# Will this change to a Trainium2 kernel pass its check?

The kernel runs 3 model parts in a row (nemotron, olmoe, olmo) on the 8 cores of one Trainium2 chip. It is written with Tile and Bass and kept as a source tree under src/, which a build step joins into one file. The check builds it, runs it in the instruction-level simulator with the race detector on, and compares the outputs with a reference. The source before the change passes.

## The change

~~~diff
--- a/src/olmo/config.py
+++ b/src/olmo/config.py
@@ -23,8 +23,7 @@
 NEG = -(2.0**100)
 ROW = NL // 2 + 2
 ROWS2 = 64 + B
-EARLY_KEYS = 7
-EARLY_VALUES = 6
+EARLY_VALUES = 10
 KEYS_AHEAD = 5
 PIECE = 1024
 WARM = {"a": 28, "b": 27, "z": 12, "y": 3}
--- a/src/olmo/plan.py
+++ b/src/olmo/plan.py
@@ -4,13 +4,13 @@
 SPANS = {
     "const": Span(0, 16384, ("olmoe.second_ups",)),
     "qkv": Span(16384, 24576, ("olmoe.second_ups", "olmoe.second_gates")),
-    "keys": Span(40960, 49152, ("olmoe.second_gates", "olmoe.team", "olmoe.full", "olmoe.tail", "olmoe.early_down")),
-    "values": Span(104192, 49152, ("olmoe.down",)),
+    "keys": Span(40960, 49152, ("olmoe.second_gates", "olmoe.team", "olmoe.over_every", "olmoe.tail", "olmoe.early_down")),
+    "values": Span(104192, 49152, ("olmoe.full",)),
     "x": Span(186624, 8192, ("olmoe.inbox", "olmoe.x")),
     "xn": Span(90112, 4096, ("olmoe.early_down",)),
     "work": Span(94208, 9984, ("olmoe.early_down",)),
     "more_work": Span(184000, 2304, ("olmoe.inbox",)),
-    "keys_t": Span(153344, 24576, ("olmoe.down", "olmoe.gathered", "olmoe.y")),
+    "keys_t": Span(153344, 20480, ("olmoe.down", "olmoe.gathered")),
     "outbox": Span(177920, 6080, ("olmoe.results", "olmoe.inbox")),
     "inbox": Span(194816, 12352, ("olmoe.const", "olmoe.hidden")),
     "weights": Span(186624, 7616, ("x",)),
--- a/src/olmo/schedule.py
+++ b/src/olmo/schedule.py
@@ -7,7 +7,7 @@
 from src.common.stream import short
 from src.olmo import attention, constants, mlp, oproj, out, qkv, weights
 from src.olmo.config import (
-    B, D, DC, EARLY_KEYS, FH, HC, EARLY_VALUES, KEYS_AHEAD, NG, NJ, NL, NR, NT, ROW, ROWS2,
+    B, D, DC, FH, HC, EARLY_VALUES, KEYS_AHEAD, NG, NJ, NL, NR, NT, ROW, ROWS2,
 )
 def boxes(L):
     nc = L.nc
@@ -35,33 +35,34 @@
     L.cache = {"k_past": {}, "v_past": {}}
     L.cache_areas = {"k_past": L.area("keys"), "v_past": L.area("values")}
     w_q, *w_k_v = weights.qkv_loads(L)
-    keys = weights.cache_loads(L, "k_past", range(EARLY_KEYS))
+    keys = weights.cache_loads(L, "k_past", range(NG))
     values = weights.cache_loads(L, "v_past", range(EARLY_VALUES))
     loads = [w_q, *keys[:KEYS_AHEAD], *w_k_v, *keys[KEYS_AHEAD:], *values]
     L.stream.issue("olmo_first", [weights.row_loads(L), *short(loads)])
 def second_loads(L):
-    keys, values = ("k_past", range(EARLY_KEYS, NG)), ("v_past", range(EARLY_VALUES, NG))
-    L.stream.issue("olmo_cache", weights.cache_loads(L, *keys) + weights.cache_loads(L, *values))
-def attend(L, halves, between):
-    L.exchange.open(5, boxes(L))
+    L.stream.issue("olmo_cache", weights.cache_loads(L, "v_past", range(EARLY_VALUES, NG)))
+def attend(L, halves, rest):
+    L.exchange.open(5 + rest.slots, boxes(L) + rest.outs)
     L.nc.scalar.preload_act_table_set(LN_EXP)
     constants.build_rotation(L)
     kt = {g: attention.keys_transpose(L, g) for g in range(KEYS_AHEAD)}
     constants.add_x(L, halves)
     constants.transpose_x(L)
-    between()
     qkv.project_qk(L)
     L.exchange.share(L.ss)
-    qkv.project_v(L)
     qkv.rotate_qk(L)
     attention.open_scores(L)
+    qkv.project_v(L)
+    rest.send()
+    qkv.finish_qk(L)
+    attention.scores(L, 0, kt)
     for g in range(KEYS_AHEAD, NG):
         kt[g] = attention.keys_transpose(L, g)
-        if g == KEYS_AHEAD:
-            qkv.finish_qk(L)
-            attention.scores(L, 0, kt)
         if g == 2 * NT:
             attention.scores(L, 1, kt)
+            rest.add()
+            second_loads(L)
+            rest.store()
     attention.scores(L, NR - 1, kt)
     L.stream.issue("olmo_gate_up", weights.w_o_gate_up_loads(L))
     attention.softmax(L)
--- a/src/olmoe/finish.py
+++ b/src/olmoe/finish.py
@@ -1,9 +1,25 @@
 from src.common.base import ALU, BF16
+from src.common.constants import clear
 from src.common.exchange import Piece
 from src.common.handover import store_on_rank0
 from src.olmoe.config import DT, T, TEAM
 def hand_over(L, rows):
     rows.give((rows.tile[:], L.y[0 : rows.tile.shape[0], :]))
+class Rest:
+    def __init__(self, L):
+        self.L = L
+        area = L.area("full")
+        L.full = [[area.tile([T, DT], BF16, f"full{t}{m}") for m in range(TEAM)] for t in range(2)]
+        self.outs = [t for team in L.full for t in team]
+        for t in self.outs:
+            clear(L.nc.gpsimd, t[:])
+        self.slots = TEAM
+    def send(self):
+        collect(self.L)
+    def add(self):
+        add_halves(self.L)
+    def store(self):
+        store(self.L)
 def collect(L):
     pieces = []
     for m in range(TEAM):
--- a/src/olmoe/plan.py
+++ b/src/olmoe/plan.py
@@ -27,7 +27,7 @@
     "down": Span(104192, 49152, ("first_gates", "first_ups")),
     "tail": Span(83712, 2048, ("qkvo",)),
     "y": Span(173824, 1024, ("junk",)),
-    "full": Span(75520, 8192, ("over_every",)),
+    "full": Span(145152, 8192, ("down",)),
     "results": Span(177920, 4096, ("nemotron.late",)),
 }
 BANKS = {"psum": (0, 1, 2, 3, 4), "idle": 5, "y": (6, 7), "over_y": 6}
--- a/src/olmoe/schedule.py
+++ b/src/olmoe/schedule.py
@@ -1,10 +1,9 @@
 from src.common.base import BF16, F32
-from src.common.constants import clear
 from src.common.exchange import Box
 from src.common.handover import Handover
 from src.common.stream import short
 from src.olmoe import attention, constants, experts, finish, outproj, overflow, routing, weights
-from src.olmoe.config import BARRIER, D, DC, DT, EARLY_DOWN, EARLY_GATES, EARLY_UPS, F, T, TEAM, XT
+from src.olmoe.config import BARRIER, D, DC, EARLY_DOWN, EARLY_GATES, EARLY_UPS, F, T, TEAM, XT
 from src.olmoe.down import down
 def receive(L):
     return Handover(L.exchange, L.area("x"), [T, D], "x")
@@ -64,12 +63,7 @@
 def multiply_experts(L, rows):
     overflow.overflow(L)
     L.hid_all = L.area("team").tile([128, TEAM, F], BF16, "hid_all")
-    area = L.area("full")
-    L.full = [[area.tile([T, DT], BF16, f"full{t}{m}") for m in range(TEAM)] for t in range(2)]
-    halves = [t for team in L.full for t in team]
-    for t in halves:
-        clear(L.nc.gpsimd, t[:])
-    L.exchange.open(2 + TEAM, [L.hid_all, rows.tile, *halves], barrier=BARRIER)
+    L.exchange.open(2, [L.hid_all, rows.tile], barrier=BARRIER)
     experts.gather_tokens(L)
     experts.token_rms(L)
     experts.gate_up_half(L, 0, wait=lambda: None)
@@ -82,6 +76,6 @@
     down(L)
 def finish_layer(L, rows):
     finish.hand_over(L, rows)
-    finish.collect(L)
     L.exchange.close()
+    return finish.Rest(L)
 
--- a/src/schedule.py
+++ b/src/schedule.py
@@ -3,7 +3,6 @@
 from src.nemotron.plan import Nemotron
 from src.olmo import schedule as olmo
 from src.olmo.plan import Olmo
-from src.olmoe import finish as olmoe_finish
 from src.olmoe import schedule as olmoe
 from src.olmoe.plan import Olmoe
 def run(program):
@@ -25,12 +24,8 @@
     olmoe.multiply_experts(second, rows)
     olmo.prepare(third)
     olmo.first_loads(third)
-    olmoe.finish_layer(second, rows)
-    def rank0_result():
-        olmoe_finish.add_halves(second)
-        olmo.second_loads(third)
-        olmoe_finish.store(second)
-    olmo.attend(third, rows, rank0_result)
+    rest = olmoe.finish_layer(second, rows)
+    olmo.attend(third, rows, rest)
     olmo.project_out(third)
     olmo.multiply_mlp(third)
     olmo.finish_layer(third)
~~~

## Review

The diff moves the exchange of the olmoe halves out of finish_layer into olmo.attend, moves the area full, shortens keys_t and changes what keys and values lie over. This look asks what attend in src/olmo/schedule.py does before the change, and in what order.

~~~text
$ cat -n src/olmo/schedule.py | sed -n '1,80p'
1	from src.common.arena import Slots
2	from src.common.base import BF16, CORES, F32
3	from src.common.constants import LN_EXP, SILU
4	from src.common.exchange import Box
5	from src.common.handover import Handover
6	from src.common.order import settle_sends
7	from src.common.stream import short
8	from src.olmo import attention, constants, mlp, oproj, out, qkv, weights
9	from src.olmo.config import (
10	    B, D, DC, EARLY_KEYS, FH, HC, EARLY_VALUES, KEYS_AHEAD, NG, NJ, NL, NR, NT, ROW, ROWS2,
11	)
12	def boxes(L):
13	    nc = L.nc
14	    L.v_dram = nc.dram_tensor("v_new_rows", [B, NL], BF16)
15	    L.ss = Box("ss", [1, 2 * B], F32, L.const, L.const, stacked=True)
16	    L.a = Box("a", [B, NL], BF16, L.outbox, L.inbox)
17	    L.b = Box("b", [B, ROW], F32, L.outbox, L.inbox)
18	    L.hid = [L.more_work.tile([B, HC], BF16, f"hid{k}") for k in range(2)]
19	    L.hidt = [L.work.tile([128, FH, B], BF16, f"hidt{k}") for k in range(2)]
20	    L.z_mine = L.outbox.tile([B, D], BF16, "z_mine")
21	    L.z_all = L.inbox.tile([B, CORES, NL], BF16, "z_all")
22	    L.d_mine = L.outbox.tile([B, ROW], F32, "d_mine")
23	    L.d_all = L.const.tile([ROWS2, 4, ROW], F32, "d_all")
24	    nc.gpsimd.memset(L.d_all[:], 0.0)
25	    L.ss_m = L.const.tile([ROWS2, 1], F32, "ss_m")
26	    nc.gpsimd.memset(L.ss_m[:], 1.0)
27	    L.junk = [L.const.tile([B, 128], BF16, f"junk{n}") for n in range(2)]
28	    L.keys_t = Slots(L.area("keys_t"), [128, NJ, 128], BF16)
29	    return [L.ss.every, L.a.every, L.b.every, L.z_all, L.d_all]
30	def receive(L):
31	    return Handover(L.exchange, L.area("x"), [B, CORES, 2 * D // CORES], "x_halves")
32	def prepare(L):
33	    constants.build_attention_constants(L)
34	def first_loads(L):
35	    L.cache = {"k_past": {}, "v_past": {}}
36	    L.cache_areas = {"k_past": L.area("keys"), "v_past": L.area("values")}
37	    w_q, *w_k_v = weights.qkv_loads(L)
38	    keys = weights.cache_loads(L, "k_past", range(EARLY_KEYS))
39	    values = weights.cache_loads(L, "v_past", range(EARLY_VALUES))
40	    loads = [w_q, *keys[:KEYS_AHEAD], *w_k_v, *keys[KEYS_AHEAD:], *values]
41	    L.stream.issue("olmo_first", [weights.row_loads(L), *short(loads)])
42	def second_loads(L):
43	    keys, values = ("k_past", range(EARLY_KEYS, NG)), ("v_past", range(EARLY_VALUES, NG))
44	    L.stream.issue("olmo_cache", weights.cache_loads(L, *keys) + weights.cache_loads(L, *values))
45	def attend(L, halves, between):
46	    L.exchange.open(5, boxes(L))
47	    L.nc.scalar.preload_act_table_set(LN_EXP)
48	    constants.build_rotation(L)
49	    kt = {g: attention.keys_transpose(L, g) for g in range(KEYS_AHEAD)}
50	    constants.add_x(L, halves)
51	    constants.transpose_x(L)
52	    between()
53	    qkv.project_qk(L)
54	    L.exchange.share(L.ss)
55	    qkv.project_v(L)
56	    qkv.rotate_qk(L)
57	    attention.open_scores(L)
58	    for g in range(KEYS_AHEAD, NG):
59	        kt[g] = attention.keys_transpose(L, g)
60	        if g == KEYS_AHEAD:
61	            qkv.finish_qk(L)
62	            attention.scores(L, 0, kt)
63	        if g == 2 * NT:
64	            attention.scores(L, 1, kt)
65	    attention.scores(L, NR - 1, kt)
66	    L.stream.issue("olmo_gate_up", weights.w_o_gate_up_loads(L))
67	    attention.softmax(L)
68	    attention.transpose_weights(L)
69	    for g in range(NG):
70	        attention.weighted_values(L, g)
71	        if g == 3:
72	            attention.denominators(L)
73	    L.stream.issue("olmo_down", weights.down_loads(L))
74	    attention.mix_to_rows(L)
75	def project_out(L):
76	    L.exchange.share(L.a)
77	    constants.build_gains(L)
78	    L.keep_warm("a")
79	    oproj.output_projection(L)
80	    L.exchange.share(L.b)
~~~

boxes, which attend calls at line 46, makes keys_t a Slots area at line 28; attend transposes five groups at line 49 and group 5 at line 59 before scores 0 at line 62. The diff cuts keys_t from 24576 to 20480 bytes. This look asks what values NJ, NG, NT, NR and B have in src/olmo/config.py.

~~~text
$ cat -n src/olmo/config.py | sed -n '1,45p'
1	from src.common.base import BY_COLUMN, BY_ENTRY, BY_ROW, EIGHT_WAY
2	B = 48
3	D = 2048
4	DC = D // 128
5	HL = 2
6	HD = 128
7	S = 256
8	NL = HL * HD
9	FL = 1024
10	FB = FL // 128
11	FH = FB // 2
12	HC = FL // 2
13	PAIRS = B * HL
14	GP = 8
15	NG = PAIRS // GP
16	SG = 128 // GP
17	NJ = S // SG
18	NJ1 = NJ + 1
19	EPS = 1e-06
20	SCALE = 0.088388348
21	NT = 4
22	NR = NG // NT
23	NEG = -(2.0**100)
24	ROW = NL // 2 + 2
25	ROWS2 = 64 + B
26	EARLY_KEYS = 7
27	EARLY_VALUES = 6
28	KEYS_AHEAD = 5
29	PIECE = 1024
30	WARM = {"a": 28, "b": 27, "z": 12, "y": 3}
31	SHARDS = {name: BY_COLUMN for name in ("w_q", "w_k", "w_v", "w_o", "w_gate", "w_up")}
32	SHARDS |= {name: BY_ENTRY for name in ("g_qn", "g_kn", "g_a2", "g_m2")}
33	SHARDS |= {"w_down": BY_ROW, "k_past": (None, EIGHT_WAY, None, None), "v_past": (None, EIGHT_WAY, None, None)}
~~~

Line 1 of src/olmo/schedule.py imports Slots from src/common/arena.py. This look asks how Slots deals out and reuses its slots, and how an Area places a tile.

~~~text
$ cat -n src/common/arena.py | sed -n '1,80p'
1	from contextlib import contextmanager
2	from typing import NamedTuple
3	from concourse import mybir
4	from src.common.base import F32
5	TOP = 210944
6	BANKS = 8
7	BANK = 2048
8	class Span(NamedTuple):
9	    start: int
10	    size: int
11	    over: tuple = ()
12	    @property
13	    def end(self):
14	        return self.start + self.size
15	class Plan(NamedTuple):
16	    spans: dict
17	    banks: dict
18	def width(shape, dtype):
19	    n = mybir.dt.size(dtype)
20	    for k in shape[1:]:
21	        n *= k
22	    return -(-n // 32) * 32
23	def merge(constants, **layers):
24	    full = lambda layer, name: name if "." in name else f"{layer}.{name}"
25	    spans = {
26	        full(layer, name): span._replace(over=tuple(full(layer, one) for one in span.over))
27	        for layer, (spans, _) in layers.items()
28	        for name, span in spans.items()
29	    }
30	    banks = {full(layer, name): bank for layer, (_, banks) in layers.items() for name, bank in banks.items()}
31	    return Plan(spans | {"constants": constants}, banks)
32	def check(plan):
33	    names = list(plan.spans)
34	    for k, name in enumerate(names):
35	        span, before, todo = plan.spans[name], set(), [*plan.spans[name].over]
36	        while todo:
37	            one = todo.pop()
38	            assert one in names[:k], f"{name} lies over {one}, which the plan does not list ahead of it"
39	            if one not in before:
40	                before.add(one)
41	                todo += plan.spans[one].over
42	        assert span.end <= TOP, f"{name} ends {span.end - TOP} bytes above SBUF"
43	        for other in names[:k]:
44	            shared = min(span.end, plan.spans[other].end) - max(span.start, plan.spans[other].start)
45	            assert shared <= 0 or other in before, f"{name} and {other} share {shared} bytes"
46	    for name, banks in plan.banks.items():
47	        every = [banks] if isinstance(banks, int) else [*banks.values()] if isinstance(banks, dict) else banks
48	        assert all(bank in range(BANKS) for bank in every), f"{name} is in a bank that PSUM does not have"
49	class Area:
50	    def __init__(self, sbuf, name, span):
51	        self.sbuf, self.name, self.span, self.next = sbuf, name, span, 0
52	    def tile(self, shape, dtype, name, at=None):
53	        place = self.next if at is None else at
54	        end = place + width(shape, dtype)
55	        if at is None:
56	            self.next = end
57	        assert end <= self.span.size, f"{self.name} is {end - self.span.size} bytes too small for {name}"
58	        return self.sbuf.tile(shape, dtype, name=name, offset=self.span.start + place)
59	class Slots:
60	    def __init__(self, area, shape, dtype):
61	        self.area, self.shape, self.dtype, self.turn = area, shape, dtype, 0
62	        self.count = area.span.size // width(shape, dtype)
63	    def tile(self, name):
64	        at = self.turn % self.count * width(self.shape, self.dtype)
65	        self.turn += 1
66	        return self.area.tile(self.shape, self.dtype, name, at=at)
67	class Ring:
68	    def __init__(self, arena, name):
69	        self.arena, self.name, self.turn = arena, name, 0
70	    def next(self):
71	        self.turn += 1
72	        return (self.turn - 1) % len(self.arena.plan.banks[self.name])
73	    def tile(self, shape, dtype, name="ps"):
74	        return self.arena.bank(self.name, self.next(), dtype, shape, name)
75	class Arena:
76	    def __init__(self, sbuf, psum, plan):
77	        check(plan)
78	        self.sbuf, self.psum, self.plan = sbuf, psum, plan
79	    def area(self, name):
80	        return Area(self.sbuf, name, self.plan.spans[name])
~~~

Printed constants give NG 12 and slots of 16 x 128 x 2 = 4096 bytes, so five slots remain; Slots reuses them by turn. The open hazards are slot reuse, remote writes into full, and counts. This look, from the diff hunk, asks what collect, add_halves and store in src/olmoe/finish.py read and write.

~~~text
$ cat -n src/olmoe/finish.py | sed -n '1,60p'
1	from src.common.base import ALU, BF16
2	from src.common.exchange import Piece
3	from src.common.handover import store_on_rank0
4	from src.olmoe.config import DT, T, TEAM
5	def hand_over(L, rows):
6	    rows.give((rows.tile[:], L.y[0 : rows.tile.shape[0], :]))
7	def collect(L):
8	    pieces = []
9	    for m in range(TEAM):
10	        senders = (m, m + TEAM) if m else (TEAM,)
11	        whole = [L.full[r // TEAM][m][:] for r in senders]
12	        pieces.append(Piece(lambda r: L.full[r // TEAM][r % TEAM], L.y, whole, senders))
13	    L.exchange.to_rank0(pieces, by_port=True)
14	def add_halves(L):
15	    area = L.area("results")
16	    L.result = [area.tile([T, DT], BF16, f"res{m}") for m in range(TEAM)]
17	    for m, res in enumerate(L.result):
18	        mine = L.full[0][m] if m else L.y
19	        L.nc.vector.tensor_tensor(out=res[:], in0=mine[:], in1=L.full[1][m][:], op=ALU.add)
20	def store(L):
21	    store_on_rank0(L.tc, [(L.out[:, DT * m : DT * (m + 1)], res[:]) for m, res in enumerate(L.result)])
~~~

The diff changes the open(2 + TEAM, ...) of the expert phase to open(2, ...) and widens the open in attend. This look asks how src/common/exchange.py, imported at line 4 of src/olmo/schedule.py, counts slots, assigns semaphores, and orders open, sends and close.

~~~text
$ cat -n src/common/exchange.py | sed -n '1,80p'
1	from contextlib import ExitStack, contextmanager
2	from typing import Callable, NamedTuple
3	import concourse.bass as bass
4	from src.common.base import CORES, EVERYONE
5	from src.common.matmul import product
6	from src.common.order import no_wait_for
7	from src.common.routes import ALL_ENGINES, PORTS, address, arms, engines, port_rows
8	TO_SLOTS = "R p f -> S p R f"
9	STACKED = {2: "R p f -> S (R p) f", 3: "R p a f -> S (R p) a f"}
10	SLICES = "R p S f -> S p R f"
11	ROW_SLICES = "R (S a) f -> S (R a) f"
12	class Piece(NamedTuple):
13	    place: Callable
14	    mine: object
15	    whole: list
16	    senders: tuple = tuple(range(1, CORES))
17	class Box:
18	    def __init__(self, name, shape, dtype, outbox, inbox, stacked=False):
19	        rows, *rest = shape
20	        self.mine = outbox.tile(shape, dtype, f"{name}_mine")
21	        whole = [CORES * rows, *rest] if stacked else [rows, CORES, *rest]
22	        self.every = inbox.tile(whole, dtype, f"{name}_every")
23	        self.pattern = STACKED[len(shape)] if stacked else TO_SLOTS
24	class Exchange:
25	    def __init__(self, tc):
26	        self.tc = tc
27	        self.cc, self.slots = None, []
28	        self.sends = {}
29	    def open(self, slots, outs, barrier=None):
30	        shared = [t[:] for t in outs]
31	        self.stack = ExitStack()
32	        self.cc = self.stack.enter_context(
33	            self.tc.collective(replica_groups=EVERYONE, shared_outs=shared, sems=slots, stream=barrier)
34	        )
35	        self.slots = list(self.cc.sems)
36	    def close(self):
37	        assert not self.slots, f"{len(self.slots)} slots too many"
38	        self.stack.close()
39	    @contextmanager
40	    def block(self, *args, **kwargs):
41	        self.open(*args, **kwargs)
42	        yield self
43	        self.close()
44	    def slot(self):
45	        return self.slots.pop(0)
46	    def _broadcast(self, dst, src, slot, **pattern):
47	        inc = self.cc.remote_dma_broadcast_einops(dst, src, remote_sem=slot, **pattern)
48	        self.sends.setdefault(dst.tensor.name, []).append(self.cc.last_trigger)
49	        return inc
50	    def share(self, box):
51	        self.gather((box.every[:], box.mine[:]), pattern=box.pattern)
52	    def gather(self, *pairs, pattern=TO_SLOTS):
53	        slot = self.slot()
54	        total = sum([self._broadcast(dst, src, slot, repeat=pattern) for dst, src in pairs])
55	        self.cc.wait_inc(slot, total, acquire=[dst for dst, _ in pairs])
56	    def scatter(self, *pairs, pattern=SLICES):
57	        for _ in self.scatter_by_steps(*pairs, pattern=pattern):
58	            pass
59	    def scatter_by_steps(self, *pairs, pattern=SLICES):
60	        slot, total = self.slot(), 0
61	        for dst, src in pairs:
62	            total += self._broadcast(dst, src, slot, rearrange=pattern)
63	            yield
64	        self.cc.wait_inc(slot, total, acquire=[dst for dst, _ in pairs])
65	    def to_rank0(self, pieces, using=ALL_ENGINES, by_port=False, sent=None, last=False):
66	        slots = [self.slot() for _ in pieces]
67	        if sent:
68	            sent.pieces += len(pieces)
69	        for arm, me in arms(self.tc):
70	            for piece, slot in zip(pieces, slots):
71	                if me in piece.senders and by_port:
72	                    self._send_by_port(arm, me, piece, slot)
73	                elif me in piece.senders:
74	                    self._send(arm, me, piece, slot, using, sent)
75	            if me == 0:
76	                for piece, slot in zip(pieces, slots):
77	                    total = sum((engines(arm, r, 0) & using).bit_count() for r in piece.senders)
78	                    self.cc.wait_inc(slot, total, acquire=piece.whole)
79	            elif last:
80	                ends = sent.pieces * (engines(arm, me, 0) & using).bit_count()
~~~

The slots are popped in order, so ss takes the first and collect the next TEAM; collect reads L.y, now inside attend. y lies at 173824, which the shortened keys_t frees. This look asks, over the printed plan spans, which areas share bytes with y, full and results, and what each lies over.

~~~text
$ grep -rnE 'Span\(|BANKS|^    "|^(TEAM|T|DT|BARRIER)\b.*=' src/olmo/plan.py
5:    "const": Span(0, 16384, ("olmoe.second_ups",)),
6:    "qkv": Span(16384, 24576, ("olmoe.second_ups", "olmoe.second_gates")),
7:    "keys": Span(40960, 49152, ("olmoe.second_gates", "olmoe.team", "olmoe.full", "olmoe.tail", "olmoe.early_down")),
8:    "values": Span(104192, 49152, ("olmoe.down",)),
9:    "x": Span(186624, 8192, ("olmoe.inbox", "olmoe.x")),
10:    "xn": Span(90112, 4096, ("olmoe.early_down",)),
11:    "work": Span(94208, 9984, ("olmoe.early_down",)),
12:    "more_work": Span(184000, 2304, ("olmoe.inbox",)),
13:    "keys_t": Span(153344, 24576, ("olmoe.down", "olmoe.gathered", "olmoe.y")),
14:    "outbox": Span(177920, 6080, ("olmoe.results", "olmoe.inbox")),
15:    "inbox": Span(194816, 12352, ("olmoe.const", "olmoe.hidden")),
16:    "weights": Span(186624, 7616, ("x",)),
17:    "w_o": Span(16384, 8192, ("qkv",)),
18:    "gates": Span(40960, 32768, ("keys",)),
19:    "ups": Span(73728, 16384, ("keys",)),
20:    "late_ups": Span(24576, 16384, ("qkv",)),
21:    "down": Span(104192, 32768, ("values",)),
22:    "result": Span(136960, 6144, ("values",)),
23:    "silu": Span(143104, 4096, ("values",)),
25:BANKS = {"flips": (0, 1, 2), "psum": (3, 4, 5, 6, 7)}
~~~

The diff hunk of src/olmoe/plan.py moves full over down. This look asks for every olmoe span with its over list, so that the overlap assertion printed at src/common/arena.py line 45 can be worked for full, y and the olmo areas.

~~~text
$ cat -n src/olmoe/plan.py | sed -n '1,70p'
1	from src.common.arena import Span
2	from src.common.layer import Layer
3	from src.olmoe.config import WARM
4	SPANS = {
5	    "const": Span(194816, 5504, ("nemotron.attention",)),
6	    "seeds": Span(200320, 2048, ("nemotron.attention",)),
7	    "rows": Span(202368, 4096),
8	    "qkvo": Span(71424, 32768, ("nemotron.up",)),
9	    "first_gates": Span(104192, 32768, ("nemotron.up", "nemotron.down")),
10	    "first_ups": Span(136960, 32768, ("nemotron.down",)),
11	    "x": Span(190720, 4096, ("nemotron.mid", "nemotron.attention")),
12	    "inbox": Span(182016, 8704, ("nemotron.keep", "nemotron.mid", "nemotron.attention")),
13	    "xt": Span(169728, 8192, ("nemotron.down",)),
14	    "attention": Span(16384, 19168, ("nemotron.x2", "nemotron.h2", "nemotron.rows2")),
15	    "partial": Span(169728, 8192, ("xt",)),
16	    "second_gates": Span(36640, 32768, ("nemotron.rows2", "nemotron.hidden", "nemotron.sums")),
17	    "second_ups": Span(0, 32768, ("attention", "nemotron.results")),
18	    "early_down": Span(85760, 16384, ("qkvo",)),
19	    "over_team": Span(71424, 4096, ("qkvo",)),
20	    "over_every": Span(75520, 8192, ("qkvo",)),
21	    "over_x": Span(169728, 8192, ("partial",)),
22	    "over_work": Span(200320, 4160, ("seeds", "rows")),
23	    "team": Span(71424, 4096, ("over_team",)),
24	    "gathered": Span(169728, 4096, ("over_x",)),
25	    "junk": Span(173824, 4096, ("over_x",)),
26	    "hidden": Span(200320, 7168, ("over_work", "nemotron.more_late")),
27	    "down": Span(104192, 49152, ("first_gates", "first_ups")),
28	    "tail": Span(83712, 2048, ("qkvo",)),
29	    "y": Span(173824, 1024, ("junk",)),
30	    "full": Span(75520, 8192, ("over_every",)),
31	    "results": Span(177920, 4096, ("nemotron.late",)),
32	}
33	BANKS = {"psum": (0, 1, 2, 3, 4), "idle": 5, "y": (6, 7), "over_y": 6}
34	class Olmoe(Layer):
35	    name = "olmoe"
36	    areas = ("const", "attention", "inbox", "hidden")
37	    rings = ("psum",)
38	    idle_matmuls = WARM
39	    def __init__(self, program, out):
40	        super().__init__(program, out)
41	        self.pid_act = self.nc.scalar.partition_id()
~~~

The printed spans show y at 173824 to 174848 now clear of keys_t, which ends at 153344 + 20480 = 173824, and full inside down and values. This look asks who uses the outbox, flips, psum, cache and keys_t names across src/olmo, to find conflicts in the reordered steps.

~~~text
$ grep -rnE '^def |flips|outbox|cache|v_dram|keys_t|\.psum|L\.junk|order|no_wait' src/olmo
src/olmo/schedule.py:6:from src.common.order import settle_sends
src/olmo/schedule.py:12:def boxes(L):
src/olmo/schedule.py:14:    L.v_dram = nc.dram_tensor("v_new_rows", [B, NL], BF16)
src/olmo/schedule.py:16:    L.a = Box("a", [B, NL], BF16, L.outbox, L.inbox)
src/olmo/schedule.py:17:    L.b = Box("b", [B, ROW], F32, L.outbox, L.inbox)
src/olmo/schedule.py:20:    L.z_mine = L.outbox.tile([B, D], BF16, "z_mine")
src/olmo/schedule.py:22:    L.d_mine = L.outbox.tile([B, ROW], F32, "d_mine")
src/olmo/schedule.py:27:    L.junk = [L.const.tile([B, 128], BF16, f"junk{n}") for n in range(2)]
src/olmo/schedule.py:28:    L.keys_t = Slots(L.area("keys_t"), [128, NJ, 128], BF16)
src/olmo/schedule.py:30:def receive(L):
src/olmo/schedule.py:32:def prepare(L):
src/olmo/schedule.py:34:def first_loads(L):
src/olmo/schedule.py:35:    L.cache = {"k_past": {}, "v_past": {}}
src/olmo/schedule.py:36:    L.cache_areas = {"k_past": L.area("keys"), "v_past": L.area("values")}
src/olmo/schedule.py:38:    keys = weights.cache_loads(L, "k_past", range(EARLY_KEYS))
src/olmo/schedule.py:39:    values = weights.cache_loads(L, "v_past", range(EARLY_VALUES))
src/olmo/schedule.py:42:def second_loads(L):
src/olmo/schedule.py:44:    L.stream.issue("olmo_cache", weights.cache_loads(L, *keys) + weights.cache_loads(L, *values))
src/olmo/schedule.py:45:def attend(L, halves, between):
src/olmo/schedule.py:49:    kt = {g: attention.keys_transpose(L, g) for g in range(KEYS_AHEAD)}
src/olmo/schedule.py:59:        kt[g] = attention.keys_transpose(L, g)
src/olmo/schedule.py:75:def project_out(L):
src/olmo/schedule.py:85:def multiply_mlp(L):
src/olmo/schedule.py:103:def finish_layer(L):
src/olmo/mlp.py:6:def gate_up(L, half, chunks):
src/olmo/mlp.py:8:        L.ps_gu = [L.psum.tile([128, HC], F32, "ps_gu") for _ in range(2)]
src/olmo/mlp.py:14:def silu_product(L, half):
src/olmo/mlp.py:20:def transpose_hidden(L, half):
src/olmo/mlp.py:21:    ps = L.flips.tile([128, FH, B], BF16)
src/olmo/mlp.py:23:def down_block(L, half, f, q):
src/olmo/mlp.py:29:def down(L, blocks):
src/olmo/mlp.py:31:        L.ps_z = [[L.psum.tile([128, 512], F32, "ps_z") for _ in range(2)] for _ in range(2)]
src/olmo/mlp.py:35:def finish_down(L):
src/olmo/mlp.py:44:def sum_partials(L):
src/olmo/mlp.py:46:    tiles = [L.psum.tile([128, 128], F32, "ps_sum") for _ in range(2)]
src/olmo/mlp.py:51:        (on.packed, 2): [L.d_mine, L.gains, *L.junk, *tiles],
src/olmo/mlp.py:64:            square = nc.scalar.activation(L.junk[n][:], ps[n], ACT.Square, accum_out=total)
src/olmo/constants.py:7:def build_gains(L):
src/olmo/constants.py:8:    ps = L.psum.tile([B, 2, NL], F32, "ps_gain")
src/olmo/constants.py:14:def build_rotation(L):
(99 lines in all)
~~~

The listing was cut at 40 lines but shows psum ring draws in src/olmo/mlp.py; the banks of that ring are 3 to 7. The diff moves project_v behind open_scores. This look asks which banks and tiles project_qk, project_v, rotate_qk and finish_qk draw.

~~~text
$ cat -n src/olmo/qkv.py | sed -n '1,80p'
1	from src.common.base import ACT, ALU, BF16, CORES, F32, over_last
2	from src.common.matmul import chain
3	from src.common.norms import inverse_sqrt
4	from src.olmo.config import B, D, DC, GP, HD, HL, NG, NL, NR, NT, SG
5	def project_qk(L):
6	    nc, work = L.nc, L.work
7	    L.ps_qk = L.psum.tile([128, 2 * HL, B], F32, "ps_qk")
8	    for t, w in enumerate((L.w_q, L.w_k)):
9	        for h in range(HL):
10	            heads = slice(h * HD, (h + 1) * HD)
11	            chain(nc, L.ps_qk[:, HL * t + h, :], [(w[:, c, heads], L.xt[:, c, :]) for c in range(DC)])
12	    sq = work.tile([128, 2 * HL, B], BF16, "sq")
13	    nc.scalar.activation(sq[:], L.ps_qk[:], ACT.Square)
14	    ps_ss = L.psum.tile([1, 2, B], F32, "ps_ss")
15	    chain(nc, ps_ss[:], [(L.ones[:, 0:1], sq[:, h::HL, :]) for h in range(HL)])
16	    nc.vector.tensor_copy(L.ss.mine[:], ps_ss[:].rearrange("o t b -> o (t b)"))
17	def rotate_qk(L):
18	    nc = L.nc
19	    qkg = L.work.tile([128, 2 * HL, B], F32, "qkg")
20	    nc.vector.tensor_tensor(qkg[:], L.ps_qk[:], over_last(L.gqk, B), ALU.mult)
21	    ps = L.psum.tile([128, 2 * HL, B], F32, "ps_rot")
22	    chain(nc, ps[:], [(L.rot[:], qkg[:])])
23	    L.qk_rot = L.work.tile([128, 2 * HL, B], F32, "qk_rot")
24	    nc.scalar.copy(L.qk_rot[:], ps[:])
25	def project_v(L):
26	    nc = L.nc
27	    ps_v = L.flips.tile([B, NL], F32, "ps_v")
28	    chain(nc, ps_v[:], [(L.xt[:, c, :], L.w_v[:, c, :]) for c in range(DC)])
29	    vn = L.work.tile([B, NL], BF16, "vn")
30	    nc.scalar.copy(vn[:], ps_v[:])
31	    nc.gpsimd.dma_start(out=L.v_dram[:, :], in_=vn[:])
32	    src = L.v_dram.rearrange("b n -> (b n)").rearrange("(g i e) -> i g e", g=NG, i=GP)
33	    nc.gpsimd.dma_start(out=L.v_new[0:128:SG, :, :], in_=src)
34	def finish_qk(L):
35	    nc, work = L.nc, L.work
36	    ps_t = L.flips.tile([128, 2, B], F32, "ps_t")
37	    chain(nc, ps_t[:].rearrange("p t b -> p (t b)"), [(L.ones_f[:CORES, :], L.ss.every[:])])
38	    r = work.tile([128, 2, B], F32, "r_qk")
39	    inverse_sqrt(nc, r[:], ps_t[:], L.eps, 1.0 / D)
40	    qt = L.more_work.tile([128, B, HL], BF16, "qt")
41	    nc.vector.tensor_tensor(
42	        qt[:], L.qk_rot[:, 0:HL, :].rearrange("p h b -> p b h"),
43	        over_last(r[:, 0, :], HL), ALU.mult,
44	    )
45	    q = qt[:].rearrange("p b h -> p (b h)").rearrange("p (s t i) -> p s t i", s=NR, t=NT)
46	    for s in range(NR):
47	        nc.vector.tensor_copy(L.qm[:, s, :, GP * s : GP * (s + 1)], q[:, s])
48	    nc.vector.tensor_tensor(
49	        L.kt_new[:].rearrange("p g i s -> p (g i) s")[:, :, 0].rearrange("p (b h) -> p b h", h=HL),
50	        L.qk_rot[:, HL : 2 * HL, :].rearrange("p h b -> p b h"),
51	        over_last(r[:, 1, :], HL), ALU.mult,
52	    )
~~~

open_scores and scores are called around the moved project_v in src/olmo/schedule.py. This look asks which psum banks src/olmo/attention.py holds open and how long, and when kt slots and scores are read.

~~~text
$ cat -n src/olmo/attention.py | sed -n '1,80p'
1	from src.common.activations import RowSoftmax
2	from src.common.base import ALU, BF16, F32
3	from src.common.matmul import chain, product
4	from src.common.pipeline import transposed
5	from src.olmo.config import B, GP, HD, HL, NG, NJ, NJ1, NR, NT, PAIRS, SCALE
6	def keys_transpose(L, g):
7	    kt = L.keys_t.tile("kt")
8	    n = 4 if g == NG - 1 else 8
9	    for k, j0 in enumerate(range(0, NJ, n)):
10	        sources = [L.cache["k_past"][g][:, j * HD : (j + 1) * HD] for j in range(j0, j0 + n)]
11	        transposed(L.nc, k, kt[:, j0 : j0 + n, :], L.flips.tile([128, n, 128], BF16)[:], sources, L.ident[:])
12	    return kt
13	def open_scores(L):
14	    L.ps_s = [L.psum.tile([128, 512 if k < 4 else 128], F32, "ps_s") for k in range(5)]
15	    a = L.mask_a[:].rearrange("p s i -> p (s i)")
16	    for k, ps in enumerate(L.ps_s):
17	        b = L.mask_b[:, :4] if k < 4 else L.mask_b[:, 4:]
18	        for t in range(NT):
19	            product(L.nc, ps[32 * t : 32 * t + 32, :], a, b, stop=False)
20	def scores(L, rnd, kt):
21	    last = rnd == NR - 1
22	    for k, ps in enumerate(L.ps_s):
23	        for t in range(NT):
24	            g = NT * rnd + t
25	            cols = kt[g][:, 4 * k : 4 * k + 4, :] if k < 4 else L.kt_new[:, g]
26	            product(L.nc, ps[32 * t : 32 * t + 32, :], L.qm[:, rnd, t, :], cols, start=False, stop=last)
27	def softmax(L):
28	    L.rows = RowSoftmax(L.nc, L.work, 128, len(L.ps_s), "rows", joint=True)
29	    L.rows.joint_max([ps[:] for ps in L.ps_s], SCALE)
30	    L.weights = L.area("weights")
31	    L.e = L.weights.tile([128, NJ1 * 128], BF16, "e")
32	    for k, ps in enumerate(L.ps_s):
33	        L.rows.exp(k, L.e[:, 512 * k : 512 * k + ps.shape[1]], ps[:], scale=SCALE)
34	def transpose_weights(L):
35	    L.et = L.weights.tile([128, NJ1, PAIRS], BF16, "et")
36	    perm = L.perm[:].rearrange("p s t i -> p (s t i)")
37	    for j0, j1 in ((0, 8), (8, NJ1)):
38	        sources = [L.e[:, 128 * j : 128 * (j + 1)] for j in range(j0, j1)]
39	        transposed(L.nc, 0, L.et[:, j0:j1, :], L.flips.tile([128, j1 - j0, PAIRS], BF16)[:], sources, perm)
40	def denominators(L):
41	    nc, work = L.nc, L.work
42	    diag = work.tile([128, PAIRS], F32, "diag_den")
43	    L.rows.invert()
44	    L.rows.divide(0, diag[:], L.perm_f[:].rearrange("p s t i -> p (s t i)"))
45	    ps = L.psum.tile([128, PAIRS], F32, "ps_den")
46	    chain(nc, ps[:], [(L.ones_f[:], diag[:])])
47	    L.rden = work.tile([128, PAIRS], F32, "rden")
48	    nc.vector.tensor_copy(L.rden[:], ps[:])
49	def weighted_values(L, g):
50	    if g == 0:
51	        L.ps_mix = L.psum.tile([128, PAIRS], F32, "ps_mix")
52	    cols = slice(g * GP, (g + 1) * GP)
53	    values = [L.cache["v_past"][g][:, j * HD : (j + 1) * HD] for j in range(NJ)] + [L.v_new[:, g, :]]
54	    chain(L.nc, L.ps_mix[:, cols], [(v, L.et[:, j, cols]) for j, v in enumerate(values)])
55	def mix_to_rows(L):
56	    nc, work = L.nc, L.work
57	    mt = work.tile([128, HL, B], BF16, "mixt")
58	    nc.vector.tensor_tensor(
59	        mt[:], L.ps_mix[:].rearrange("p (b h) -> p h b", h=HL), L.rden[:].rearrange("p (b h) -> p h b", h=HL), ALU.mult
60	    )
61	    rows = L.a.mine[:].rearrange("b (h e) -> b h e", h=HL)
62	    transposed(nc, 0, rows, L.flips.tile([B, HL, HD], BF16)[:], [mt[:, h, :] for h in range(HL)], L.ident[:])
~~~

No psum conflict shows: project_v draws from flips, and scores 0 reads slots 0 to 3 before group 5 takes slot 0. Keys 7 and 8 at 69632 to 77824 overlap hid_all at 71424, a shared out still open. This look asks where the library treats shared_outs and sems.

~~~text
$ grep -rnE 'shared_outs|def collective|def wait_inc|_shared|sems\b.*(assert|max|range|<)|def remote_dma' lib/concourse
(library or docs, not printed)
~~~

The grep was cut at 40 lines; it pointed to lib/concourse/tile_rust.pyi line 695, collective_wait_slots, and to remote DMA definitions in lib/concourse/bass.py. This look asks how the stubs around line 695 describe the opening barrier, reuse of shared outputs and the limit on slots.

~~~text
$ cat -n lib/concourse/tile_rust.pyi | sed -n '655,734p'
(library or docs, not printed)
~~~

The stub lines name the slot functions but do not show shared-output reuse, the opening barrier or a slot limit, so those remain open. The printed slot turns close the slot reuse in keys_t; the remote writes into full stay open.

## Verdict

1. The change sends y halves inside attend, moves full to 145152, loads all keys and ten value groups early, and cuts keys_t to 20480 bytes.
2. Slots: NJ 16 gives 16 x 128 x 2 = 4096 bytes, so five slots (arena.py:62). scores 0 now precedes group 5, which takes slot 0. Groups 5 to 8 take slots 0 to 3; scores 1 reads groups 4 to 7 in slots 4, 0, 1, 2 before group 9 takes slot 4. Group 10 takes slot 0 after that. This closes the slot reuse in keys_t.
3. Memory: keys_t ends at 173824, where y starts, so y survives until the send. Ten values, if 4096 bytes each, end at 145152, where full starts; values 10 and 11 are issued after add_halves reads full. The over lists reach every overlap in the two printed plans.
4. Counts: open(2) leaves hand_over its slot, likely after one for hidden; attend opens 5 + TEAM. exchange.py:45 pops ss first, then the TEAM slots, in the same order on each core.
5. PSUM: project_v draws from flips (qkv.py:27), so moving it leaves the psum ring unchanged.
6. Open: early keys cover hid_all at 71424 before that exchange closes, and values 10 and 11 cover full while its exchange is open; the library lines for shared outputs and for a slot limit were not read. Tracking of tile memory likely orders these. This risk weighs most and likely comes out harmless, so the kernel likely passes.

Forecast: passes.

## The check

~~~text
tile_stack_nemotron_olmoe_olmo_b.py: 50 modules, 2710 lines
Relative error of output 0 in the simulator: 6.171e-03
Relative error of output 1 in the simulator: 7.142e-03
Relative error of output 2 in the simulator: 8.684e-03
1 passed
~~~

## What the pass rests on

The changed kernel passes. The choice under study is the call of scores 0 ahead of the group-5 transpose, since arena.py line 62 leaves five slots. This look asks what docs/ says of tiles placed at an explicit offset.

~~~text
$ grep -rnE 'offset=|overlap|potentially conflicting|tile slot' docs
(library or docs, not printed)
~~~

Starting from the slot turns printed in src/common/arena.py lines 63 to 66, this look asks for the present text of attend in the changed src/olmo/schedule.py.

~~~text
$ cat -n src/olmo/schedule.py | sed -n '40,80p'
40	    loads = [w_q, *keys[:KEYS_AHEAD], *w_k_v, *keys[KEYS_AHEAD:], *values]
41	    L.stream.issue("olmo_first", [weights.row_loads(L), *short(loads)])
42	def second_loads(L):
43	    L.stream.issue("olmo_cache", weights.cache_loads(L, "v_past", range(EARLY_VALUES, NG)))
44	def attend(L, halves, rest):
45	    L.exchange.open(5 + rest.slots, boxes(L) + rest.outs)
46	    L.nc.scalar.preload_act_table_set(LN_EXP)
47	    constants.build_rotation(L)
48	    kt = {g: attention.keys_transpose(L, g) for g in range(KEYS_AHEAD)}
49	    constants.add_x(L, halves)
50	    constants.transpose_x(L)
51	    qkv.project_qk(L)
52	    L.exchange.share(L.ss)
53	    qkv.rotate_qk(L)
54	    attention.open_scores(L)
55	    qkv.project_v(L)
56	    rest.send()
57	    qkv.finish_qk(L)
58	    attention.scores(L, 0, kt)
59	    for g in range(KEYS_AHEAD, NG):
60	        kt[g] = attention.keys_transpose(L, g)
61	        if g == 2 * NT:
62	            attention.scores(L, 1, kt)
63	            rest.add()
64	            second_loads(L)
65	            rest.store()
66	    attention.scores(L, NR - 1, kt)
67	    L.stream.issue("olmo_gate_up", weights.w_o_gate_up_loads(L))
68	    attention.softmax(L)
69	    attention.transpose_weights(L)
70	    for g in range(NG):
71	        attention.weighted_values(L, g)
72	        if g == 3:
73	            attention.denominators(L)
74	    L.stream.issue("olmo_down", weights.down_loads(L))
75	    attention.mix_to_rows(L)
76	def project_out(L):
77	    L.exchange.share(L.a)
78	    constants.build_gains(L)
79	    L.keep_warm("a")
80	    oproj.output_projection(L)
~~~

The grep pointed to docs/trainium-docs/programming-models/02-tile.md line 48, on hand-placed tiles and their first write; attend now calls scores 0 at line 58 before group 5. This look asks what the first write waits for.

~~~text
$ cat -n docs/trainium-docs/programming-models/02-tile.md | sed -n '44,72p'
(library or docs, not printed)
~~~

The page lines showed that, for a tile placed with offset=, Tile holds back the first write until the last use of every tile written earlier on the same bytes. What becomes of the five-slot keys_t ring when scores 0 follows scores 1?

With five slots, group 5 writes the bytes of group 0, so scores 0 must be able to run before that write. Line 58 of src/olmo/schedule.py gives this order. Placed behind scores 1, scores 0 is still the last use of group 0, and the first write of group 5 waits for it. Scores 1 reads group 5, and scores 0 adds into the same ps_s tiles after scores 1. That likely closes a cycle between the slot, scores 1 and scores 0, which the build should refuse as a deadlock.

~~~diff
--- a/src/olmo/schedule.py
+++ b/src/olmo/schedule.py
@@ -55,11 +55,11 @@
     qkv.project_v(L)
     rest.send()
     qkv.finish_qk(L)
-    attention.scores(L, 0, kt)
     for g in range(KEYS_AHEAD, NG):
         kt[g] = attention.keys_transpose(L, g)
         if g == 2 * NT:
             attention.scores(L, 1, kt)
+            attention.scores(L, 0, kt)
             rest.add()
             second_loads(L)
             rest.store()
~~~

A deadlock at the build is likely: Tile's scheduler should report instructions or a tile slot waiting, with a kt tile of src/olmo/attention.py line 7 waiting for the last use of an earlier kt tile, before the 8 cores run.

~~~text
tile_stack_nemotron_olmoe_olmo_b.py: 50 modules, 2710 lines
E   concourse.bass_interp.DeadlockException: Deadlock detected!
E   Tile kt_4672 (needed by I-4692, InstTensorCopy from src/common/pipeline.py:4) is waiting for a slot of tag 'offset=153344 bytes=4096 bufs=1 align_bytes=32' of pool 'sbuf' (bufs=1); all of that tag's slots are held by kt_4233.
E   Tile ps_4704 (needed by I-4705, InstMatmult from src/common/matmul.py:21) is waiting for a slot of tag 'offset=2048 bytes=2048 bufs=1 align_bytes=32' of pool 'psum' (bufs=1); all of that tag's slots are held by ps_4673.
E   Tile v_past10_4804 (needed by I-5960, InstRemoteWaitInc from src/common/stream.py:31) is waiting for a slot of tag 'offset=145152 bytes=4096 bufs=1 align_bytes=32' of pool 'sbuf' (bufs=1); live tiles on the bytes of that tag's free slots: full01_4181, full02_4182, full03_4183.
E   If the tiles on a line above must be live at the same time, raise bufs= for their tag or give some of them another tag.
E   If tiles on the same bytes must be live at the same time, give one of them other bytes, for example with offset= or a larger ring window.
Core 0 deadlocked waiting for tile slot kt_4672 (space=SB, bytes=524288, tag=Some("offset=153344 bytes=4096 bufs=1 align_bytes=32_sbuf_95")) in I-4692
Core 0 deadlocked waiting for tile slot kt_4672 (space=SB, bytes=524288, tag=Some("offset=153344 bytes=4096 bufs=1 align_bytes=32_sbuf_95")) in I-4682
Core 0 deadlocked waiting for tile slot ps_4704 (space=PSUM, bytes=262144, tag=Some("offset=2048 bytes=2048 bufs=1 align_bytes=32_psum_98")) in I-4705
Core 0 deadlocked waiting for tile slot v_past10_4804 (space=SB, bytes=524288, tag=Some("offset=145152 bytes=4096 bufs=1 align_bytes=32_sbuf_95")) in I-5960
(cores stuck: [0]; every core's waits and its program are in check.log)
1 failed
~~~

## Why

With keys_t cut to five slots, group 5 takes group 0's bytes at offset 153344. By docs/trainium-docs/programming-models/02-tile.md, a tile placed with offset= gets its first write only after the last use of tiles written earlier on its bytes. The changed kernel calls scores 0, the last use of group 0, before that transpose, and passed. With scores 0 behind scores 1, the build deadlocked: kt_4672 waited for the slot held by kt_4233, and a matmul instruction for the flips bank held by ps_4673. The run does not separate this stuck instruction from the order of the two scores calls; no run isolates full or the early loads. In these runs the build held with scores 0 called before the transpose that reuses group 0's slot, and failed with it called after.

Read before the verdict: src/olmo/schedule.py:1-80, src/olmo/config.py:1-45, src/common/arena.py:1-80, src/olmoe/finish.py:1-60, src/common/exchange.py:1-80, src/olmoe/plan.py:1-70, src/olmo/qkv.py:1-80, src/olmo/attention.py:1-80, lib/concourse/tile_rust.pyi:655-734.
